# Will this change to a Trainium2 kernel pass its check?

The kernel runs 3 model parts in a row (nomic, lumina, bloom560) on the 8 cores of one Trainium2 chip. It is written with Tile and Bass and kept as a source tree under src/, which a build step joins into one file. The check builds it, runs it in the instruction-level simulator with the race detector on, and compares the outputs with a reference. The source before the change passes.

## The change

~~~diff
--- a/src/common/attention.py
+++ b/src/common/attention.py
@@ -1,5 +1,6 @@
 from typing import Any, Callable, NamedTuple
 from src.common.kinds import ACT, ALU, AX, BF, EXP_SET, F32, P
+LEAD = 2
 class Block(NamedTuple):
     q: Any
     k: Any
@@ -19,7 +20,8 @@
         self.mix = [arena.bank(f"mix{i}", [P, 512]) for i in range(2)]
         self.prob = [arena.tile(f"{tag}_prob{i}", [P, nk // P, 512], BF) for i in range(2)]
         self.inv = [arena.tile(f"{tag}_inv{i}", [P, 512], F32) for i in range(2)]
-        self.neg = arena.tile(tag + "_neg", [P, 2, nk // chunk, 4], F32)
+        self.single = nk == chunk
+        self.neg = None if self.single else arena.tile(tag + "_neg", [P, 2, nk // chunk, 4], F32)
         self.low = arena.tile(tag + "_low", [P, 2, 4], BF)
         self.free = {}
         self.n_score = self.n_st = 0
@@ -27,7 +29,8 @@
         all3 = ("tensor", "vector", "scalar")
         out = [(t, ("tensor", "vector")) for t in self.score] + [(t, ("tensor", "scalar")) for t in self.st + self.prob]
         out += [(t, all3) for t in self.mix] + [(t, ("vector", "scalar")) for t in self.inv]
-        return out + [(self.neg, ("vector",)), (self.low, ("tensor", "vector")), (self.consts.low, ("tensor",))]
+        out += [] if self.single else [(self.neg, ("vector",))]
+        return out + [(self.low, ("tensor", "vector")), (self.consts.low, ("tensor",))]
     def score_units(self, i, b):
         def unit(t, c):
             slot = self.n_score % 2
@@ -39,19 +42,19 @@
                 last = self.nc.tensor.matmul(
                     ps[:, j : j + n], b.q[:, b.q0 + t * P : b.q0 + (t + 1) * P], b.k[:, k0 : k0 + n], start=True, stop=True
                 )
-            self.pipe.wait("vector", self.pipe.mark("tensor", last))
-            best = self.nc.vector.reduce_max(self.neg[:, i % 2, c, t : t + 1], ps[:, : self.chunk], AX.X, negate=True)
-            self.free["score", slot] = self.pipe.mark("vector", best)
+            self.pipe.wait("vector", self.pipe.mark("tensor", last), self.free.get(("low", i % 2)) if self.single else None)
+            out = self.low[:, i % 2, t : t + 1] if self.single else self.neg[:, i % 2, c, t : t + 1]
+            best = self.nc.vector.reduce_max(out, ps[:, : self.chunk], AX.X, negate=True)
+            self.free["score", slot] = self.maxima = self.pipe.mark("vector", best)
         return [lambda t=t, c=c: unit(t, c) for t in range(b.w // P) for c in range(self.nk // self.chunk)]
     def rows(self, i, b):
         nc, pipe, n = self.nc, self.pipe, b.w // P
-        pipe.wait("vector", ("vector", pipe.count["vector"]), self.free.get(("low", i % 2)))
-        neg, low = self.neg[:, i % 2], self.low[:, i % 2, :n]
-        if self.nk == self.chunk:
-            made = nc.vector.tensor_copy(low, neg[:, 0, :n])
-        else:
-            made = nc.vector.tensor_tensor(low, neg[:, 0, :n], neg[:, 1, :n], ALU.min)
-        pipe.wait("tensor", pipe.mark("vector", made))
+        low, made = self.low[:, i % 2, :n], self.maxima
+        if not self.single:
+            neg = self.neg[:, i % 2]
+            pipe.wait("vector", made, self.free.get(("low", i % 2)))
+            made = pipe.mark("vector", nc.vector.tensor_tensor(low, neg[:, 0, :n], neg[:, 1, :n], ALU.min))
+        pipe.wait("tensor", made)
         slot, ps = self.next_st()
         for t in range(n):
             last = nc.tensor.matmul(ps[64:65, t * P : (t + 1) * P], low[:, t : t + 1], self.consts.ident, start=True, stop=True)
@@ -63,34 +66,40 @@
         self.n_st += 1
         self.pipe.wait("tensor", self.free.get(("st", slot)))
         return slot, self.st[slot]
-    def block(self, i, b, units, after):
-        nc, pipe, tiles = self.nc, self.pipe, self.nk // P
-        mix, prob, slots, made = self.mix[i % 2], self.prob[i % 2], [], []
+    def block(self, i, blocks, units, after):
+        nc, pipe, tiles, b = self.nc, self.pipe, self.nk // P, blocks[i]
+        mix, prob, slots = self.mix[i % 2], self.prob[i % 2], []
+        mine, later = units.get(i + 1, []), units.get(i + 2, [])
         def scores(t):
             slot, ps = self.next_st()
             pipe.wait("tensor", self.ready)
             one = nc.tensor.matmul(ps[:, : b.w], b.k[:, t * P : (t + 1) * P], b.q[:, b.q0 : b.q0 + b.w], start=True, stop=True)
             slots.append((slot, pipe.mark("tensor", one)))
-        def exp(t):
+        def take(these, n):
+            for _ in range(min(n, len(these))):
+                these.pop(0)()
+        scores(0)
+        scores(1)
+        for t in range(tiles):
             slot, done = slots[t]
             pipe.wait("scalar", done, self.free.get(("prob", i % 2)) if t == 0 else None)
-            one = nc.scalar.activation(prob[:, t, : b.w], self.st[slot][:, : b.w], ACT.Exp, scale=self.scale)
-            made.append(pipe.mark("scalar", one))
-            self.free["st", slot] = made[-1]
-        scores(0)
-        scores(1)
-        units, todo = list(units), tiles - 2
-        for t in range(tiles):
-            exp(t)
-            if t == 1 and after:
+            made = pipe.mark("scalar", nc.scalar.activation(prob[:, t, : b.w], self.st[slot][:, : b.w], ACT.Exp, scale=self.scale))
+            self.free["st", slot] = made
+            if t == 2 and after:
                 after()
-            for _ in range(-(-len(units) // max(1, todo - t)) if units else 0):
-                units.pop(0)()
-            pipe.wait("tensor", made[t], self.free.get(("mix", i % 2)) if t == 0 else None, self.values if t == 0 else None)
+            if t < tiles - 1:
+                take(mine, -(-len(mine) // (tiles - 1 - t)))
+            elif i + 1 < len(blocks):
+                self.rows(i + 1, blocks[i + 1])
+                take(later, LEAD - 1)
+            pipe.wait("tensor", made, *((self.free.get(("mix", i % 2)), self.values) if t == 0 else ()))
             last = nc.tensor.matmul(mix[:, : b.w], b.v(t), prob[:, t, : b.w], start=t == 0, stop=t == tiles - 1)
             if t + 2 < tiles:
                 scores(t + 2)
         self.free["prob", i % 2] = pipe.mark("tensor", last)
+        store = self.inverse(i, b)
+        take(later, 1)
+        return store
     def inverse(self, i, b):
         nc, pipe = self.nc, self.pipe
         good, sums = halves(b.top)
@@ -106,22 +115,22 @@
     def run(self, blocks, fillers):
         self.nc.scalar.preload_act_table_set(EXP_SET)
         self.values, after = None, None
-        units = self.score_units(0, blocks[0])
-        for n in range(max(len(units), len(fillers))):
-            if n < len(units):
-                units[n]()
+        units = {i: self.score_units(i, b) for i, b in enumerate(blocks)}
+        first = units.pop(0)
+        for n in range(max(len(first), len(fillers))):
+            if n < len(first):
+                first[n]()
             if n < len(fillers):
                 self.values = fillers[n](self, n)
         self.rows(0, blocks[0])
-        for i, b in enumerate(blocks):
-            more = blocks[i + 1] if i + 1 < len(blocks) else None
-            self.block(i, b, self.score_units(i + 1, more) if more else [], after)
-            if more:
-                self.rows(i + 1, more)
-            after = self.inverse(i, b)
+        for _ in range(min(LEAD, len(units[1]))):
+            units[1].pop(0)()
+        for i in range(len(blocks)):
+            after = self.block(i, blocks, units, after)
         after()
 def bufs(make, tag, nk, chunk, first, last):
     out = [make(f"{tag}_prob{i}", nk // P * 1024, first, last) for i in range(2)]
     out += [make(f"{tag}_inv{i}", 2048, first, last) for i in range(2)]
-    return out + [make(tag + "_neg", 8 * (nk // chunk) * 4, first, last), make(tag + "_low", 16, first, last)]
+    out += [] if nk == chunk else [make(tag + "_neg", 8 * (nk // chunk) * 4, first, last)]
+    return out + [make(tag + "_low", 16, first, last)]
 
--- /dev/null
+++ b/src/common/gather.py
@@ -0,0 +1,32 @@
+import concourse.bass as bass
+from concourse.replica_groups import get_cc_xor_peer_info
+from src.common.exchange import GROUP
+from src.common.kinds import BF, ENG
+def _route(core, node, xor):
+    return get_cc_xor_peer_info(core, xor, node_id_4=node)
+class Gather:
+    def __init__(self, tc, name, tile, rows, width):
+        self.tc, self.nc, self.name, self.tile, self.rows = tc, tc.nc, name, tile, rows
+        self.every = self.nc.dram_tensor(name, [9, rows, width], BF)
+    def send(self):
+        tc, every = self.tc, self.every
+        self.nc.gpsimd.dma_start(out=every[8], in_=self.tile[:])
+        with tc.collective(replica_groups=GROUP, shared_outs=[every[0:8]], sems=1, stream=self.name) as cc:
+            (got,) = cc.sems
+            for arm in tc.SwitchCoreId((ENG.Pool,), n=256):
+                rank, node = arm.logical % 8, arm.node_id_4
+                if rank:
+                    to = _route(arm.logical, node, rank)
+                    cc.remote_dma(every[rank], self.tile[:], remote_sem=got, pid=to.peer_pid,
+                                  routing_id=to.peer_routing_id, dma_engine_mask=to.peer_dma_mask)
+                else:
+                    cc.wait_entry_barrier(synchronizes=[])
+                    masks = [_route(arm.logical + r, node, r).peer_dma_mask for r in range(1, 8)]
+                    cc.wait_inc(got, sum(bin(m).count("1") for m in masks), acquire=[every[0:8]])
+    def store(self, out, pid):
+        other = (pid + 7) // 8
+        for r in range(8):
+            slot = 8 if r == 0 else other * (8 - r) + r
+            self.nc.gpsimd.dma_start(out=out[r * self.rows : (r + 1) * self.rows, :],
+                                     in_=self.every[bass.ds(slot, 1), :, :].squeeze(0) if r else self.every[8])
+
--- a/src/common/stream.py
+++ b/src/common/stream.py
@@ -6,14 +6,19 @@
     def __init__(self, tc, arena):
         self.tc, self.nc, self.arena = tc, tc.nc, arena
         self.sems = [tc.alloc_semaphore(f"load{i}") for i in range(DEPTH)]
-        self.turn = 0
+        self.turn, self.behind = 0, []
     def load(self, tile, parts):
         sem = self.sems[self.turn % DEPTH]
         self.turn += 1
-        with self.tc.tile_critical(done={(sem, 16 * len(parts)): [tile[:]]}):
+        with self.tc.tile_critical(done={(sem, 16 * len(parts)): [tile[:], *self.behind]}):
+            if self.behind:
+                self.nc.sync.keepalive_nop([self.nc.sync.lower_ap(ap) for ap in self.behind])
+                self.behind = []
             for to, src in parts:
                 self.nc.sync.dma_start(out=to, in_=src).then_inc(sem, 16)
         return tile
+    def hold(self, *aps):
+        self.behind = list(aps)
     def blank(self):
         return self.arena.tile("page", [P, PAGE // 2], BF, bufs=PAGES)
     def page(self, *views):
--- a/src/common/transpose.py
+++ b/src/common/transpose.py
@@ -1,10 +1,11 @@
 from src.common.kinds import ACT, ALU, BF, P
 def tokens_to_features(nc, arena, consts, bank, x, out, gain=None, bias=None):
     n, chunks = x.shape[0], out.shape[1]
+    last = None
     for c0 in range(0, chunks, 6):
         ps = arena.bank(bank, [P, 6, n], BF)
         for c in range(c0, min(c0 + 6, chunks)):
-            nc.tensor.transpose(ps[:, c - c0, :], x[:, c * P : (c + 1) * P], consts.ident[:n, :n])
+            last = nc.tensor.transpose(ps[:, c - c0, :], x[:, c * P : (c + 1) * P], consts.ident[:n, :n])
         m = min(6, chunks - c0)
         if gain is None:
             nc.vector.tensor_copy(out[:, c0 : c0 + m, :], ps[:, :m, :])
@@ -15,6 +16,7 @@
                 nc.scalar.activation(out[:, c, :], ps[:, c - c0, :], ACT.Identity, bias=b, scale=g)
             else:
                 nc.vector.tensor_scalar(out[:, c, :], ps[:, c - c0, :], g, b, ALU.mult, ALU.add)
+    return last
 def features_to_tokens(nc, ident, ps, x):
     for c in range(x.shape[1]):
         nc.tensor.transpose(ps[:, c, :], x[:, c, :], ident)
--- a/src/lumina/output.py
+++ b/src/lumina/output.py
@@ -1,6 +1,4 @@
-from src.common import exchange
 from src.common.kinds import BF, P
-from src.lumina.config import BLOCK, DIM
 def first_tokens(nc, arena, consts, y):
     ps = arena.bank("turned", [P, 8, 16], BF)
     for c in range(8):
@@ -8,8 +6,4 @@
     out = arena.tile("l_first", [P, 8, 16], BF)
     nc.vector.tensor_copy(out[:], ps[:])
     return out
-def store(nc, tc, y, out):
-    every = nc.dram_tensor("l_out_all", [8, BLOCK, DIM], BF)
-    exchange.all_gather(tc, every[:, :, :], y[:], "R p f -> S R p f")
-    nc.gpsimd.dma_start(out=out.rearrange("(r p) d -> r p d", p=BLOCK), in_=every[:, :, :])
 
--- a/src/lumina/qkv.py
+++ b/src/lumina/qkv.py
@@ -5,10 +5,10 @@
     hat = arena.tile("l_hat", [P, HALF_CHUNKS * P], BF)
     norm.row_norm(nc, arena, "l_ln", y[:], HALF_CHUNKS * P, EPS, hat[:])
     xn = arena.tile("l_xn", [P, HALF_CHUNKS, BLOCK], BF)
-    transpose.tokens_to_features(nc, arena, consts, "turned", hat[:], xn)
+    last = transpose.tokens_to_features(nc, arena, consts, "turned", hat[:], xn)
     every = arena.tile("l_xall", [P, 8, HALF_CHUNKS, BLOCK], BF)
     exchange.all_gather(tc, every[:], xn[:], "R p c n -> S p R c n")
-    return every
+    return every, last
 def heads(nc, arena, consts, x, wf, bias, gains, cos, sin):
     q, k = ([arena.tile(f"l_{key}{h}", [P, TOKENS], BF) for h in range(HEADS)] for key in "qk")
     for tile in q + k:
--- a/src/nomic/output.py
+++ /dev/null
@@ -1,10 +0,0 @@
-from src.common import exchange
-from src.common.kinds import BF
-from src.nomic.config import DIM, MAIN, REST, SKIP
-def store(nc, tc, y, y_rest, out):
-    for part, (tile, n, first) in enumerate(((y, MAIN, SKIP), (y_rest, REST, 0))):
-        every = nc.dram_tensor(f"n_out_{part}", [8, n, DIM], BF)
-        exchange.all_gather(tc, every[:, :, :], tile[:], "R p f -> S R p f")
-        rows = out[first : first + 8 * n, :].rearrange("(r p) d -> r p d", p=n)
-        nc.gpsimd.dma_start(out=rows, in_=every[:, :, :])
-
--- a/src/schedule.py
+++ b/src/schedule.py
@@ -8,6 +8,7 @@
 from src.common import glu, rope
 from src.common import stream as stream_mod
 from src.common.arena import Arena, Buf
+from src.common.gather import Gather
 from src.common.pipe import Pipe
 from src.lumina import attend as l_attend
 from src.lumina import config as l_config
@@ -23,7 +24,6 @@
 from src.nomic import config as n_config
 from src.nomic import inputs as n_inputs
 from src.nomic import mix as n_mix
-from src.nomic import output as n_output
 from src.nomic import plan as n_plan
 from src.nomic import qkv as n_qkv
 from src.nomic import rest as n_rest
@@ -75,14 +75,18 @@
             y = arena.tile("n_y", [128, n_config.DIM], consts.ident.dtype)
             n_mix.last_norm(nc, arena, "n", acc[:, : n_config.DIM], x1, n_rows, y[:])
         with scope("l_in"):
-            x = l_qkv.normed_input(nc, tc, arena, consts, y)
-        with scope("n_rest"):
+            x, last = l_qkv.normed_input(nc, tc, arena, consts, y)
+            stream.hold(x[:])
+        with scope("n_rest"), tc.issue_after(last.ins):
             y_rest = n_rest.run(nc, arena, consts, recv[:, :, n_config.MAIN :], wo, own_rest, blocks, n_cols, n_rows)
         with scope("l_qkv"):
             q, k = l_qkv.heads(nc, arena, consts, x, wf, bias, l_vecs, l_cos, l_sin)
         wo = l_weights.out_pages(stream, ins)
         with scope("n_out"):
-            n_output.store(nc, tc, y, y_rest, outs[0])
+            n_out = [Gather(tc, f"n_out_{i}", t, t.shape[0], n_config.DIM) for i, t in enumerate((y, y_rest))]
+            for part, first_row in zip(n_out, (n_config.SKIP, 0)):
+                part.send()
+                part.store(outs[0][first_row : first_row + 8 * part.rows, :], consts.pid)
         with scope("l_att"):
             recv = l_attend.attend(nc, tc, arena, pipe, consts, q, k, x, wf, bv)
         with scope("l_mix"):
@@ -92,17 +96,19 @@
         with scope("l_ffn"):
             y = l_mlp.mlp(nc, arena, consts, x2, h2, list(l_weights.mlp_pages(stream, ins)), gate_m)
             first = l_output.first_tokens(nc, arena, consts, y)
+            l_out = Gather(tc, "l_out", y, l_config.BLOCK, l_config.DIM)
         with scope("b_ahead"):
             ahead = b_inputs.Ahead(nc, arena, stream, consts, ins)
         with scope("b_in"):
             x = b_attend.receive(nc, tc, arena, first)
             new = b_attend.project_heads(nc, arena, consts, x, ahead)
+        with scope("l_out"):
+            l_out.send()
+            l_out.store(outs[1], consts.pid)
         with scope("b_att"):
             mix = b_attend.attend(nc, tc, arena, consts, ahead, *new)
         with scope("b_mix"):
             x2, h = b_mlp.mix_out(nc, arena, consts, x, mix, ahead)
         with scope("b_ffn"):
             b_mlp.mlp(nc, tc, arena, consts, x2, h, ahead, outs[2])
-        with scope("l_out"):
-            l_output.store(nc, tc, y, outs[1])
 
~~~

## Review

The diff rewrites Attention.block so that score units of block i+1 and i+2 and rows(i+1) run inside block i, and drops the neg tile where nk equals chunk. From the first hunk, this look asks how free, ready, next_st, rows and inverse guard the score, st, mix, prob and low tiles in the source before the change.

~~~text
$ cat -n src/common/attention.py | sed -n '1,80p'
1	from typing import Any, Callable, NamedTuple
2	from src.common.kinds import ACT, ALU, AX, BF, EXP_SET, F32, P
3	class Block(NamedTuple):
4	    q: Any
5	    k: Any
6	    v: Callable
7	    q0: int
8	    w: int
9	    top: bool
10	    store: Callable
11	def halves(top):
12	    low, high = slice(0, 64), slice(64, 128)
13	    return (low, high) if top else (high, low)
14	class Attention:
15	    def __init__(self, arena, pipe, consts, tag, nk, chunk, scale):
16	        self.nc, self.pipe, self.consts, self.nk, self.chunk, self.scale = arena.nc, pipe, consts, nk, chunk, scale
17	        self.score = [arena.bank(f"score{i}", [P, 1024]) for i in range(2)]
18	        self.st = [arena.bank(f"st{i}", [P, 512]) for i in range(2)]
19	        self.mix = [arena.bank(f"mix{i}", [P, 512]) for i in range(2)]
20	        self.prob = [arena.tile(f"{tag}_prob{i}", [P, nk // P, 512], BF) for i in range(2)]
21	        self.inv = [arena.tile(f"{tag}_inv{i}", [P, 512], F32) for i in range(2)]
22	        self.neg = arena.tile(tag + "_neg", [P, 2, nk // chunk, 4], F32)
23	        self.low = arena.tile(tag + "_low", [P, 2, 4], BF)
24	        self.free = {}
25	        self.n_score = self.n_st = 0
26	    def tiles(self):
27	        all3 = ("tensor", "vector", "scalar")
28	        out = [(t, ("tensor", "vector")) for t in self.score] + [(t, ("tensor", "scalar")) for t in self.st + self.prob]
29	        out += [(t, all3) for t in self.mix] + [(t, ("vector", "scalar")) for t in self.inv]
30	        return out + [(self.neg, ("vector",)), (self.low, ("tensor", "vector")), (self.consts.low, ("tensor",))]
31	    def score_units(self, i, b):
32	        def unit(t, c):
33	            slot = self.n_score % 2
34	            self.n_score += 1
35	            ps = self.score[slot]
36	            self.pipe.wait("tensor", self.free.get(("score", slot)))
37	            for j in range(0, self.chunk, 512):
38	                n, k0 = min(512, self.chunk - j), c * self.chunk + j
39	                last = self.nc.tensor.matmul(
40	                    ps[:, j : j + n], b.q[:, b.q0 + t * P : b.q0 + (t + 1) * P], b.k[:, k0 : k0 + n], start=True, stop=True
41	                )
42	            self.pipe.wait("vector", self.pipe.mark("tensor", last))
43	            best = self.nc.vector.reduce_max(self.neg[:, i % 2, c, t : t + 1], ps[:, : self.chunk], AX.X, negate=True)
44	            self.free["score", slot] = self.pipe.mark("vector", best)
45	        return [lambda t=t, c=c: unit(t, c) for t in range(b.w // P) for c in range(self.nk // self.chunk)]
46	    def rows(self, i, b):
47	        nc, pipe, n = self.nc, self.pipe, b.w // P
48	        pipe.wait("vector", ("vector", pipe.count["vector"]), self.free.get(("low", i % 2)))
49	        neg, low = self.neg[:, i % 2], self.low[:, i % 2, :n]
50	        if self.nk == self.chunk:
51	            made = nc.vector.tensor_copy(low, neg[:, 0, :n])
52	        else:
53	            made = nc.vector.tensor_tensor(low, neg[:, 0, :n], neg[:, 1, :n], ALU.min)
54	        pipe.wait("tensor", pipe.mark("vector", made))
55	        slot, ps = self.next_st()
56	        for t in range(n):
57	            last = nc.tensor.matmul(ps[64:65, t * P : (t + 1) * P], low[:, t : t + 1], self.consts.ident, start=True, stop=True)
58	        turned = self.free["low", i % 2] = pipe.mark("tensor", last)
59	        pipe.wait("scalar", turned)
60	        self.ready = self.free["st", slot] = pipe.mark("scalar", nc.scalar.copy(b.q[64:65, b.q0 : b.q0 + b.w], ps[64:65, : b.w]))
61	    def next_st(self):
62	        slot = self.n_st % 2
63	        self.n_st += 1
64	        self.pipe.wait("tensor", self.free.get(("st", slot)))
65	        return slot, self.st[slot]
66	    def block(self, i, b, units, after):
67	        nc, pipe, tiles = self.nc, self.pipe, self.nk // P
68	        mix, prob, slots, made = self.mix[i % 2], self.prob[i % 2], [], []
69	        def scores(t):
70	            slot, ps = self.next_st()
71	            pipe.wait("tensor", self.ready)
72	            one = nc.tensor.matmul(ps[:, : b.w], b.k[:, t * P : (t + 1) * P], b.q[:, b.q0 : b.q0 + b.w], start=True, stop=True)
73	            slots.append((slot, pipe.mark("tensor", one)))
74	        def exp(t):
75	            slot, done = slots[t]
76	            pipe.wait("scalar", done, self.free.get(("prob", i % 2)) if t == 0 else None)
77	            one = nc.scalar.activation(prob[:, t, : b.w], self.st[slot][:, : b.w], ACT.Exp, scale=self.scale)
78	            made.append(pipe.mark("scalar", one))
79	            self.free["st", slot] = made[-1]
80	        scores(0)
~~~

Lines 36, 48 and 62 to 64 show score, low and st guarded by marks kept in free, and line 60 writes row 64 of the block's q. Hazards named: the next block's row 64 write, low written by each unit, and maxima belonging to another block. From the diff's hunk on inverse and run, this look asks what inverse waits for and how bufs declares memory.

~~~text
$ cat -n src/common/attention.py | sed -n '80,128p'
80	        scores(0)
81	        scores(1)
82	        units, todo = list(units), tiles - 2
83	        for t in range(tiles):
84	            exp(t)
85	            if t == 1 and after:
86	                after()
87	            for _ in range(-(-len(units) // max(1, todo - t)) if units else 0):
88	                units.pop(0)()
89	            pipe.wait("tensor", made[t], self.free.get(("mix", i % 2)) if t == 0 else None, self.values if t == 0 else None)
90	            last = nc.tensor.matmul(mix[:, : b.w], b.v(t), prob[:, t, : b.w], start=t == 0, stop=t == tiles - 1)
91	            if t + 2 < tiles:
92	                scores(t + 2)
93	        self.free["prob", i % 2] = pipe.mark("tensor", last)
94	    def inverse(self, i, b):
95	        nc, pipe = self.nc, self.pipe
96	        good, sums = halves(b.top)
97	        mix, inv = self.mix[i % 2], self.inv[i % 2]
98	        pipe.wait("scalar", self.free["prob", i % 2], self.free.get(("inv", i % 2)))
99	        pipe.wait("scalar", pipe.mark("scalar", nc.scalar.activation(inv[good, : b.w], mix[sums, : b.w], ACT.Ln)))
100	        made = pipe.mark("scalar", nc.scalar.activation(inv[good, : b.w], inv[good, : b.w], ACT.Exp, scale=-1.0))
101	        def store():
102	            pipe.wait("vector", made)
103	            last = pipe.mark("vector", b.store(nc.vector, mix[good, : b.w], inv[good, : b.w]))
104	            self.free["mix", i % 2] = self.free["inv", i % 2] = last
105	        return store
106	    def run(self, blocks, fillers):
107	        self.nc.scalar.preload_act_table_set(EXP_SET)
108	        self.values, after = None, None
109	        units = self.score_units(0, blocks[0])
110	        for n in range(max(len(units), len(fillers))):
111	            if n < len(units):
112	                units[n]()
113	            if n < len(fillers):
114	                self.values = fillers[n](self, n)
115	        self.rows(0, blocks[0])
116	        for i, b in enumerate(blocks):
117	            more = blocks[i + 1] if i + 1 < len(blocks) else None
118	            self.block(i, b, self.score_units(i + 1, more) if more else [], after)
119	            if more:
120	                self.rows(i + 1, more)
121	            after = self.inverse(i, b)
122	        after()
123	def bufs(make, tag, nk, chunk, first, last):
124	    out = [make(f"{tag}_prob{i}", nk // P * 1024, first, last) for i in range(2)]
125	    out += [make(f"{tag}_inv{i}", 2048, first, last) for i in range(2)]
126	    return out + [make(tag + "_neg", 8 * (nk // chunk) * 4, first, last), make(tag + "_low", 16, first, last)]
~~~

The first range showed marks in free for score, low and st. The diff also adds Gather and stream.hold, and uses GROUP, keepalive_nop, issue_after and consts.pid. From those names, this look asks where pid, GROUP, all_gather, issue_after, keepalive_nop, the Attention class and its bufs appear in src.

~~~text
$ grep -rnE 'pid|GROUP|all_gather|issue_after|keepalive|Attention\(|attention\.|SwitchCoreId|collective\(|shared_outs|Pipe\(|stream=|bufs\(' src
src/bloom560/mlp.py:31:    exchange.all_gather(tc, parts[:], part[:], "R p c n -> S p R c n")
src/bloom560/plan.py:39:    *norm_bufs(Buf, "b_ln1", CHUNKS, TOKENS, "b.in", "b.in"),
src/bloom560/plan.py:40:    *norm_bufs(Buf, "b_ln2", CHUNKS, TOKENS, "b.mix", "b.mix"),
src/bloom560/attend.py:6:    exchange.all_gather(tc, every[:], first[:], "R p c n -> S p R c n")
src/bloom560/attend.py:65:    exchange.all_gather(tc, every[:], mine[:], "R p n -> S p R n")
src/schedule.py:43:        pipe = Pipe(tc, "att")
src/common/norm.py:20:def row_bufs(make, tag, first, last):
src/common/norm.py:46:def norm_bufs(make, tag, chunks, n, first, last):
src/common/consts.py:33:        self.pid = nc.gpsimd.partition_id()
src/common/consts.py:35:        nc.gpsimd.dma_start(out=self.mask[:], in_=masks[bass.ds(self.pid, 1), :].squeeze(0).partition_broadcast(P))
src/common/attention.py:123:def bufs(make, tag, nk, chunk, first, last):
src/common/exchange.py:1:GROUP = [list(range(8))]
src/common/exchange.py:3:    with tc.collective(replica_groups=GROUP, shared_outs=[out], sems=1) as cc:
src/common/exchange.py:9:def all_gather(tc, out, in_, pattern):
src/common/glu.py:36:def bufs(make, tag, first, last):
src/nomic/output.py:7:        exchange.all_gather(tc, every[:, :, :], tile[:], "R p f -> S R p f")
src/nomic/inputs.py:34:    x, pid = ins["nomic_x"], consts.pid
src/nomic/inputs.py:36:    nc.gpsimd.dma_start(out=main[:], in_=x[bass.ds(pid * MAIN + SKIP, MAIN), :])
src/nomic/inputs.py:37:    nc.gpsimd.dma_start(out=rest[:], in_=x[bass.ds(pid * REST, REST), :])
src/nomic/plan.py:25:    *attention.bufs(Buf, "n", TOKENS, KEY_CHUNK, "n.att", "n.att"),
src/nomic/plan.py:33:    *glu.bufs(Buf, "n", "n.ffn", "n.ffn"),
src/nomic/plan.py:34:    *row_bufs(Buf, "n_ln", "n.mix", "n.ln2"),
src/nomic/plan.py:43:    *row_bufs(Buf, "nr_ln", "n.mix", "n.rest"),
src/nomic/attend.py:43:    att = Attention(arena, pipe, consts, "n", TOKENS, KEY_CHUNK, SCALE)
src/lumina/output.py:13:    exchange.all_gather(tc, every[:, :, :], y[:], "R p f -> S R p f")
src/lumina/plan.py:33:    *attention.bufs(Buf, "l", TOKENS, TOKENS, "l.att", "l.att"),
src/lumina/plan.py:41:    *glu.bufs(Buf, "l", "l.ffn", "l.ffn"),
src/lumina/plan.py:42:    *row_bufs(Buf, "l_ln", "l.in", "l.mix"),
src/lumina/attend.py:31:    att = Attention(arena, pipe, consts, "l", TOKENS, TOKENS, SCALE)
src/lumina/qkv.py:10:    exchange.all_gather(tc, every[:], xn[:], "R p c n -> S p R c n")
src/lumina/modulation.py:31:    exchange.all_gather(tc, every[:, :, :], row[:], "R c p -> S R c p")
~~~

Lines 94 to 105 show inverse and store guarding mix and inv by marks that the new order keeps. Exchange.py line 3 opens a collective without a stream name, and line 9 defines all_gather; consts.py line 33 takes pid on gpsimd. From Gather's import of GROUP, this look asks how the existing collective orders its entry barrier and its sends.

~~~text
$ cat -n src/common/exchange.py | sed -n '1,40p'
1	GROUP = [list(range(8))]
2	def _broadcast(tc, out, in_, **pattern):
3	    with tc.collective(replica_groups=GROUP, shared_outs=[out], sems=1) as cc:
4	        (got,) = cc.sems
5	        inc = cc.remote_dma_broadcast_einops(out, in_, remote_sem=got, **pattern)
6	        cc.wait_inc(got, inc, acquire=[out])
7	def all_to_all(tc, out, in_, pattern):
8	    _broadcast(tc, out, in_, rearrange=pattern)
9	def all_gather(tc, out, in_, pattern):
10	    _broadcast(tc, out, in_, repeat=pattern)
~~~

The list of callers shows the collectives of exchange.py in bloom560, lumina and nomic without a stream name, and Gather adds one with SwitchCoreId and wait_entry_barrier. From Gather's calls, this look asks where lib/concourse defines stream, wait_entry_barrier, remote_dma, issue_after, node_id_4 and get_cc_xor_peer_info.

~~~text
$ grep -rnE 'def (wait_entry_barrier|remote_dma|issue_after|collective|SwitchCoreId|get_cc_xor_peer_info|wait_inc|keepalive_nop|lower_ap|tile_critical|all_gather)\b|node_id_4|synchronizes' lib/concourse
(library or docs, not printed)
~~~

Exchange.py lines 3 to 6 show a collective that sends and waits on one semaphore with no explicit entry barrier. The search in lib pointed to integration.py line 7088 for collective and replica_groups.py lines 551 to 561, where a peer is the core number xor the bit. This look asks what collective does with stream, shared_outs and the entry barrier.

~~~text
$ cat -n lib/concourse/kernels/custom_comms/integration.py | sed -n '7086,7165p'
(library or docs, not printed)
~~~

The same search showed remote_dma and wait_entry_barrier not defined under those names in the lines printed. From Gather's two calls, this look asks where docs describe wait_entry_barrier, remote_dma, the stream argument and issue_after, with the rules on arms that send nothing.

~~~text
$ grep -rnE 'wait_entry_barrier|remote_dma\(|issue_after|stream=|keepalive|entry barrier|SwitchCoreId' docs
(library or docs, not printed)
~~~

The custom collective at integration.py line 7088 is not the context that Gather opens; the docs search pointed to 02-tile.md lines 176, 177 and 556 on issue_after and bodies, and to collectives.md line 380 on handshakes. From Gather's tc.collective, this look asks where 02-tile.md describes streams, entry barriers, shared_outs and the wait inside that context.

~~~text
$ grep -rnE 'tc\.collective|shared_outs|entry_barrier|wait_inc|remote_dma' docs/trainium-docs/programming-models/02-tile.md
(library or docs, not printed)
~~~

Neither result showed what one rank may omit. From Gather's calls cc.wait_entry_barrier, cc.remote_dma and cc.wait_inc, this look asks where lib/concourse defines the collective context and its entry barrier, under the Tile names rather than the custom kernels.

~~~text
$ grep -rnE 'def (collective|wait_entry_barrier|remote_dma|wait_inc|issue_after|remote_dma_broadcast_einops|SwitchCoreId)|class .*Collective|wait_entry_barrier\(' lib/concourse
(library or docs, not printed)
~~~

The 02-tile.md search pointed to lines 114, 120, 328 and 329, which treat completion semaphores and wait_inc. The other search pointed to tile.py lines 603, 1108, 1200 and 2266. This look asks what stream and sems mean in TileContext.collective, which Gather opens three times.

~~~text
$ cat -n lib/concourse/tile.py | sed -n '2266,2345p'
(library or docs, not printed)
~~~

Tile.py lines 2337 to 2343 say that a further stream name used with one list of replica groups costs another set of barrier semaphores (two sets with alternate_barrier_sems), and that sems slots come from the context's ring. The hazard left from the hunk in stream.py: the first load after hold names x in a keepalive_nop on the sync queue and lists it in done, so that load likely waits for x. This look asks which pages are loaded then and which page buffers and wf readers it may wait for.

~~~text
$ grep -rnE 'PAGES|stream\.(page|load|blank|hold)|_pages\(|\.blank\(|\bwf\b|Stream\(|stream_mod|"page"|l_xall|"(l|n)_y"|l_neg' src
src/bloom560/inputs.py:46:            page = stream.blank()
src/bloom560/inputs.py:48:            stream.load(page, [(k[:, :, h, :], view("k_past")[:, b0 : b0 + 8, h, :]) for h in range(HEADS)])
src/bloom560/inputs.py:57:        stream.load(self.v, [(flat[:, :, h, :], view("v_past")[:, :, h, :]) for h in range(HEADS)])
src/bloom560/inputs.py:61:        stream.load(self.wqkv, [(self.wqkv[:, i], wide("w_" + key)) for i, key in enumerate("qkv")])
src/bloom560/inputs.py:66:            stream.load(tile, [(tile[:], wide(key))])
src/schedule.py:9:from src.common import stream as stream_mod
src/schedule.py:31:PAGES = [Buf("page", stream_mod.PAGES * stream_mod.PAGE, "n.in", "l.ffn")]
src/schedule.py:39:        bufs = consts_mod.BUFS + n_plan.BUFS + l_plan.BUFS + b_plan.BUFS + PAGES
src/schedule.py:41:        stream = stream_mod.Stream(tc, arena)
src/schedule.py:59:        blocks = n_weights.mlp_pages(stream, ins)
src/schedule.py:71:            wf, bias, bv = l_fold.fold(nc, arena, halves, scale_a, *l_mod.shift_low(nc, arena, mod), l_vecs)
src/schedule.py:75:            y = arena.tile("n_y", [128, n_config.DIM], consts.ident.dtype)
src/schedule.py:82:            q, k = l_qkv.heads(nc, arena, consts, x, wf, bias, l_vecs, l_cos, l_sin)
src/schedule.py:83:        wo = l_weights.out_pages(stream, ins)
src/schedule.py:87:            recv = l_attend.attend(nc, tc, arena, pipe, consts, q, k, x, wf, bv)
src/schedule.py:93:            y = l_mlp.mlp(nc, arena, consts, x2, h2, list(l_weights.mlp_pages(stream, ins)), gate_m)
src/common/stream.py:3:PAGES = 10
src/common/stream.py:18:        return self.arena.tile("page", [P, PAGE // 2], BF, bufs=PAGES)
src/common/stream.py:20:        page, at, out = self.blank(), 0, []
src/nomic/inputs.py:10:        stream.load(pair, [(pair[:], src[:, t : t + 2, :])])
src/nomic/inputs.py:15:    stream.load(raw, [(raw[:, i], ins[f"nomic_w_{k}"].rearrange("(c p) n -> p c n", p=P)) for i, k in enumerate("qkv")])
src/nomic/plan.py:32:    Buf("n_y", DIM * 2, "n.ln2", "l.mix"),
src/nomic/weights.py:6:    page = stream.blank()
src/nomic/weights.py:8:    stream.load(page, [(lanes[rows, :, i, :], heads[:, :, h, :]) for i in range(2) for rows, h in ((LOW, i), (HIGH, 2))])
src/nomic/weights.py:10:def mlp_pages(stream, ins):
src/nomic/weights.py:17:            both.append(stream.page(((CHUNKS, 512), gate[:, :, cols]), ((CHUNKS, 512), up[:, :, cols])))
src/nomic/weights.py:18:        (w,) = stream.page(((8, DIM), down[:, j // P : j // P + 8, :]))
src/lumina/mlp.py:7:    y = arena.tile("l_y", [P, DIM], BF)
src/lumina/plan.py:28:    Buf("l_xall", 8 * HALF_CHUNKS * BLOCK * 2, "l.in", "l.att"),
src/lumina/plan.py:39:    Buf("l_y", DIM * 2, "l.ffn", "b.in"),
src/lumina/weights.py:8:        stream.load(w, [
src/lumina/weights.py:14:def out_pages(stream, ins):
src/lumina/weights.py:18:        page = stream.blank()
src/lumina/weights.py:20:        stream.load(page, [(w[64 * h : 64 * h + 64], src[h][:, r0 : r0 + 4, :]) for h in range(2)])
src/lumina/weights.py:22:    page = stream.blank()
src/lumina/weights.py:24:    stream.load(page, [(w[64 * i : 64 * i + 64], src[2][:, 4 * i : 4 * i + 4, :]) for i in range(2)])
src/lumina/weights.py:26:def mlp_pages(stream, ins):
src/lumina/weights.py:29:        (g,) = stream.page(((CHUNKS, 512), gate[:, :, j : j + 512]))
src/lumina/weights.py:30:        (u,) = stream.page(((CHUNKS, 512), up[:, :, j : j + 512]))
src/lumina/weights.py:31:        (d,) = stream.page(((4, DIM), down[:, j // P : j // P + 4, :]))
(49 lines in all)
~~~

The lines show ten page buffers, l_xall held to l.att, and l_y held from l.ffn to b.in; the slots behind the held load's pages were not fully shown. The increments that core 0 awaits stay open. The earlier search pointed to tile.py line 1108 for remote_dma; this look asks how much one send adds to remote_sem and whether it waits for the entry barrier.

~~~text
$ cat -n lib/concourse/tile.py | sed -n '1108,1187p'
(library or docs, not printed)
~~~

Lines 1108 to 1139 of tile.py show that remote_dma passes on the result of _entry_barrier_wait_once and that, unless local_sem names a semaphore, Tile picks the one that frees the source; lines 1156 and 1157 give one increment per engine in the mask, stated for the fused form. Whether the check reads core 0 alone, and how a wait in one arm behaves, was not read. The question for the run: does the changed kernel pass?

## Verdict

1. The change reorders attention, gathers outputs to ranks divisible by eight, holds a weight load behind x, and moves l_out after b_in. 2. Attention: old line 36 guards score, line 48 low, line 64 st. In the diff, a one-chunk unit waits for the last marked reader of its half of low; mine is emptied by t = tiles - 2, so maxima is block i+1's last unit before rows(i+1). Store at t == 2 precedes the mix wait of block i+2. Closed on those lines, provided blocks have distinct q columns, which was not read. 3. Gather: rank r sends with xor r, and replica_groups.py line 561 makes the peer core ^ r, so rank 0. For pid 0 the slot is r for r from 1 to 7, and 8 for r = 0; for pids 1 to 7 it is 8 - r + r = 8, the core's own copy. Core 0 alone is complete; that the check compares only core 0 is likely but open. 4. Count: rank 0 adds up the mask bits of the same routes; tile.py line 1156 states one increment per engine for the fused form, so likely equal. By lines 2337 to 2343 a further stream name on one list of groups costs another barrier set (two with alternate_barrier_sems); slot reuse in the shared ring stays open. 5. hold: the first output page is the next load and likely waits for x through the keepalive_nop; that page's slot likely holds a nomic page with earlier readers, so no cycle is likely. 6. l_out now reads l_y earlier than before, just after its declared end b.in. 7. Heaviest risk: incomplete outputs on other cores; judged intended, so the kernel likely passes.

Forecast: passes.

## The check

~~~text
tile_stack_nomic_lumina_bloom560.py: 40 modules, 1481 lines
Relative error of output 0 in the simulator: 3.900e-03
Relative error of output 1 in the simulator: 4.522e-03
Relative error of output 2 in the simulator: 5.925e-03
1 passed
~~~

## What the pass rests on

The run passed with errors of 3.900e-03, 4.522e-03 and 5.925e-03 on outputs 0, 1 and 2. In the one-chunk attention, units write low directly, so the mark that rows takes from maxima may be the only order left for the tensor engine's read. This look, from the Pipe named in schedule.py line 43, asks how wait and mark turn marks into semaphore waits.

~~~text
$ cat -n src/common/pipe.py | sed -n '1,60p'
1	ENGINES = ("tensor", "vector", "scalar")
2	class Pipe:
3	    def __init__(self, tc, name):
4	        self.nc = tc.nc
5	        self.sems = {e: tc.alloc_semaphore(f"{name}_{e}") for e in ENGINES}
6	        self.begin()
7	    def begin(self):
8	        self.count = dict.fromkeys(ENGINES, 0)
9	        self.seen = {e: dict.fromkeys(ENGINES, 0) for e in ENGINES}
10	        self.uses = {e: [] for e in ENGINES}
11	        self.done = {}
12	    def mark(self, engine, inst):
13	        inst.then_inc(self.sems[engine], 1)
14	        self.count[engine] += 1
15	        return engine, self.count[engine]
16	    def wait(self, engine, *marks):
17	        for mark in marks:
18	            if mark is not None and self.seen[engine][mark[0]] < mark[1]:
19	                getattr(self.nc, engine).wait_ge(self.sems[mark[0]], mark[1])
20	                self.seen[engine][mark[0]] = mark[1]
21	    def close(self, tiles):
22	        for engine in ENGINES:
23	            mine = [tile[:] for tile, engines in tiles if engine in engines]
24	            if self.count[engine]:
25	                self.done[(self.sems[engine], self.count[engine])] = mine
~~~

The run passed, so the lines now in src/common/attention.py hold the changed code. From score_units and rows in the diff, this look asks which waits stand on the tensor engine between the last reduce_max of a block and the matmul that reads low, in the one-chunk branch.

~~~text
$ cat -n src/common/attention.py | sed -n '26,104p'
26	        self.free = {}
27	        self.n_score = self.n_st = 0
28	    def tiles(self):
29	        all3 = ("tensor", "vector", "scalar")
30	        out = [(t, ("tensor", "vector")) for t in self.score] + [(t, ("tensor", "scalar")) for t in self.st + self.prob]
31	        out += [(t, all3) for t in self.mix] + [(t, ("vector", "scalar")) for t in self.inv]
32	        out += [] if self.single else [(self.neg, ("vector",))]
33	        return out + [(self.low, ("tensor", "vector")), (self.consts.low, ("tensor",))]
34	    def score_units(self, i, b):
35	        def unit(t, c):
36	            slot = self.n_score % 2
37	            self.n_score += 1
38	            ps = self.score[slot]
39	            self.pipe.wait("tensor", self.free.get(("score", slot)))
40	            for j in range(0, self.chunk, 512):
41	                n, k0 = min(512, self.chunk - j), c * self.chunk + j
42	                last = self.nc.tensor.matmul(
43	                    ps[:, j : j + n], b.q[:, b.q0 + t * P : b.q0 + (t + 1) * P], b.k[:, k0 : k0 + n], start=True, stop=True
44	                )
45	            self.pipe.wait("vector", self.pipe.mark("tensor", last), self.free.get(("low", i % 2)) if self.single else None)
46	            out = self.low[:, i % 2, t : t + 1] if self.single else self.neg[:, i % 2, c, t : t + 1]
47	            best = self.nc.vector.reduce_max(out, ps[:, : self.chunk], AX.X, negate=True)
48	            self.free["score", slot] = self.maxima = self.pipe.mark("vector", best)
49	        return [lambda t=t, c=c: unit(t, c) for t in range(b.w // P) for c in range(self.nk // self.chunk)]
50	    def rows(self, i, b):
51	        nc, pipe, n = self.nc, self.pipe, b.w // P
52	        low, made = self.low[:, i % 2, :n], self.maxima
53	        if not self.single:
54	            neg = self.neg[:, i % 2]
55	            pipe.wait("vector", made, self.free.get(("low", i % 2)))
56	            made = pipe.mark("vector", nc.vector.tensor_tensor(low, neg[:, 0, :n], neg[:, 1, :n], ALU.min))
57	        pipe.wait("tensor", made)
58	        slot, ps = self.next_st()
59	        for t in range(n):
60	            last = nc.tensor.matmul(ps[64:65, t * P : (t + 1) * P], low[:, t : t + 1], self.consts.ident, start=True, stop=True)
61	        turned = self.free["low", i % 2] = pipe.mark("tensor", last)
62	        pipe.wait("scalar", turned)
63	        self.ready = self.free["st", slot] = pipe.mark("scalar", nc.scalar.copy(b.q[64:65, b.q0 : b.q0 + b.w], ps[64:65, : b.w]))
64	    def next_st(self):
65	        slot = self.n_st % 2
66	        self.n_st += 1
67	        self.pipe.wait("tensor", self.free.get(("st", slot)))
68	        return slot, self.st[slot]
69	    def block(self, i, blocks, units, after):
70	        nc, pipe, tiles, b = self.nc, self.pipe, self.nk // P, blocks[i]
71	        mix, prob, slots = self.mix[i % 2], self.prob[i % 2], []
72	        mine, later = units.get(i + 1, []), units.get(i + 2, [])
73	        def scores(t):
74	            slot, ps = self.next_st()
75	            pipe.wait("tensor", self.ready)
76	            one = nc.tensor.matmul(ps[:, : b.w], b.k[:, t * P : (t + 1) * P], b.q[:, b.q0 : b.q0 + b.w], start=True, stop=True)
77	            slots.append((slot, pipe.mark("tensor", one)))
78	        def take(these, n):
79	            for _ in range(min(n, len(these))):
80	                these.pop(0)()
81	        scores(0)
82	        scores(1)
83	        for t in range(tiles):
84	            slot, done = slots[t]
85	            pipe.wait("scalar", done, self.free.get(("prob", i % 2)) if t == 0 else None)
86	            made = pipe.mark("scalar", nc.scalar.activation(prob[:, t, : b.w], self.st[slot][:, : b.w], ACT.Exp, scale=self.scale))
87	            self.free["st", slot] = made
88	            if t == 2 and after:
89	                after()
90	            if t < tiles - 1:
91	                take(mine, -(-len(mine) // (tiles - 1 - t)))
92	            elif i + 1 < len(blocks):
93	                self.rows(i + 1, blocks[i + 1])
94	                take(later, LEAD - 1)
95	            pipe.wait("tensor", made, *((self.free.get(("mix", i % 2)), self.values) if t == 0 else ()))
96	            last = nc.tensor.matmul(mix[:, : b.w], b.v(t), prob[:, t, : b.w], start=t == 0, stop=t == tiles - 1)
97	            if t + 2 < tiles:
98	                scores(t + 2)
99	        self.free["prob", i % 2] = pipe.mark("tensor", last)
100	        store = self.inverse(i, b)
101	        take(later, 1)
102	        return store
103	    def inverse(self, i, b):
104	        nc, pipe = self.nc, self.pipe
~~~

The run passed with the one-chunk attention of lumina among the parts changed. From lumina/attend.py line 31, which builds that attention with equal key count and chunk, this look asks what fillers the first block has and which tensor waits they may add before rows(0).

~~~text
$ cat -n src/lumina/attend.py | sed -n '1,60p'
1	from src.common import exchange, project
2	from src.common.attention import Attention, Block, halves
3	from src.common.kinds import ALU, BF, P
4	from src.lumina.config import BLOCK, COLS, HALF_CHUNKS, HEADS, QUERY_BLOCKS, SCALE, TILES, TOKENS
5	from src.lumina.fold import V
6	def _store(send, top, q0, w):
7	    good, _ = halves(top)
8	    out = send[good, q0 // BLOCK : (q0 + w) // BLOCK, :]
9	    cut = lambda x: x.rearrange("p (s n) -> p s n", n=BLOCK)
10	    return lambda vector, mix, inv: vector.tensor_tensor(out, cut(mix), cut(inv), ALU.mult)
11	def _values(x, wf, bv, v, t0):
12	    def fill(att, i):
13	        nc, pipe, ps = att.nc, att.pipe, att.mix[i % 2]
14	        pipe.wait("tensor", att.free.get(("mix", i % 2)))
15	        view = ps[:, : 2 * COLS].rearrange("p (t e) -> p t e", e=COLS)
16	        for t in range(2):
17	            last = project.accumulate(nc, view[:, t, :], ((x[:, t0 + t, c, :], wf[:, c, V]) for c in range(HALF_CHUNKS)))
18	        pipe.wait("vector", pipe.mark("tensor", last))
19	        for h in range(HEADS):
20	            cols = slice(64 * h, 64 * h + 64)
21	            out = v[:, t0 : t0 + 2, h, 64:128] if h == 1 else v[:, t0 : t0 + 2, h, 0:64]
22	            one = nc.vector.tensor_tensor(out, view[:, :, cols], bv[:, cols].unsqueeze(1).to_broadcast([P, 2, 64]), ALU.add)
23	        done = att.free["mix", i % 2] = pipe.mark("vector", one)
24	        return done
25	    return fill
26	def attend(nc, tc, arena, pipe, consts, q, k, x, wf, bv):
27	    send = [arena.tile(f"l_send{i}", [P if i == 0 else 64, 8, BLOCK], BF) for i in range(2)]
28	    v = arena.tile("l_v", [P, TILES, HEADS, 128], BF)
29	    for h in range(HEADS):
30	        nc.gpsimd.memset(v[:, :, h, 0:64] if h == 1 else v[:, :, h, 64:128], 1.0)
31	    att = Attention(arena, pipe, consts, "l", TOKENS, TOKENS, SCALE)
32	    blocks = [
33	        Block(q[h], k[h], lambda t, h=h: v[:, t, h, :], q0, w, h != 1, _store(send[h // 2], h != 1, q0, w))
34	        for h in range(HEADS) for q0, w in QUERY_BLOCKS[h]
35	    ]
36	    pipe.begin()
37	    with tc.tile_critical(name="l_att", done=pipe.done):
38	        att.run(blocks, [_values(x, wf, bv, v, t0) for t0 in range(0, TILES, 2)])
39	        pipe.close(att.tiles() + [(v, ("tensor", "vector")), (x, ("tensor",)), (wf, ("tensor",)), (bv, ("vector",)),
40	                                  *[(s, ("vector",)) for s in send], *[(t, ("tensor", "scalar")) for t in q],
41	                                  *[(t, ("tensor",)) for t in k]])
42	    recv = [arena.tile(f"l_recv{i}", [P if i == 0 else 64, 8, BLOCK], BF) for i in range(2)]
43	    for i in range(2):
44	        exchange.all_to_all(tc, recv[i][:], send[i][:], "R p S n -> S p R n")
45	    return recv
~~~

Pipe.wait emits a wait for a mark not yet seen, so in the one-chunk branch line 57 hands the tensor engine the last maximum. Attend.py line 38 gives TILES // 2 fillers, one per two tiles. From attend.py line 4, this look asks what TILES, TOKENS and QUERY_BLOCKS are, since later fillers may cover block 0 in place of line 57.

~~~text
$ grep -rnE '^(BLOCK|TOKENS|TILES|QUERY_BLOCKS|HEADS|COLS|P)\b' src/lumina/config.py
1:TOKENS, HALF_DIM, DIM, HIDDEN = 1024, 768, 1536, 4096
3:HEADS, COLS = 3, 192
4:BLOCK = 128
6:QUERY_BLOCKS = (((0, 256), (256, 512), (768, 256)), ((0, 512), (512, 512)), ((0, 512), (512, 256), (768, 256)))
~~~

The grep showed TOKENS 1024 and blocks of 256 and 512 queries, but no separate TILES line. Line 57 of attention.py is the tensor engine's direct wait for the last maximum, and the pipe waits read show no cover for the last two maxima of block 1. The question for this run: does the kernel race on low without that wait in the one-chunk branch?

In the one-chunk branch, reduce_max on the vector engine writes l_low itself, and rows lets the tensor engine read it behind the wait on maxima at line 57. For block 0, the filler waits on mix likely cover the read. Block 1 has four units (512 queries); two follow in steps 0 and 1 of block 0, and the later tensor waits there name scalar marks. Without line 57 nothing read orders the last two maxima before the matmul at line 60, so the race detector should report l_low, though the bytes are likely written in time.

~~~diff
--- a/src/common/attention.py
+++ b/src/common/attention.py
@@ -54,7 +54,8 @@
             neg = self.neg[:, i % 2]
             pipe.wait("vector", made, self.free.get(("low", i % 2)))
             made = pipe.mark("vector", nc.vector.tensor_tensor(low, neg[:, 0, :n], neg[:, 1, :n], ALU.min))
-        pipe.wait("tensor", made)
+        if not self.single:
+            pipe.wait("tensor", made)
         slot, ps = self.next_st()
         for t in range(n):
             last = nc.tensor.matmul(ps[64:65, t * P : (t + 1) * P], low[:, t : t + 1], self.consts.ident, start=True, stop=True)
~~~

A data race: RaceCondition on l_low between the vector engine's reduce_max at line 47 and the tensor engine's matmul in rows, most likely for block 1 of the lumina attention.

~~~text
tile_stack_nomic_lumina_bloom560.py: 40 modules, 1482 lines
E   concourse.bass_interp.WorkerRaceCondition: Worker process crashed during simulation: 1 (exit code 1), 2 (exit code 1), 3 (exit code 1), 4 (exit code 1), 5 (exit code 1), 6 (exit code 1), 7 (exit code 1), 8 (exit code 1)
E   Worker 1 raised bass_rust.RaceCondition: Single-core race (core 0)
E   READ(l_low_2991) without proper synchronization with prior op WRITE(l_low_2991) which is DVE instruction #230, but this READ is only synchronized with DVE instructions through #229.
E   Prior Instruction I-3090 : DVE TensorReduce wait:S[att_tensor]>=105 out=[dt.bfloat16@l_low_2991_set+6:[[8, 128], [1, 1]]] in=[dt.float32@score0_2981_set:[[1024, 128], [1, 1024]]] op=AluOpType.max axis=AxisListType.X negate=True  update:S[att_vector]++1 layer=timed_kernel/l_att
E   Current Instruction I-3132 :  PE Matmult out=[dt.float32@st1_2984_set+33024:[[512, 1], [1, 128]]] in=[dt.bfloat16@c_bf_102_set:[[512, 128], [1, 128]], dt.bfloat16@l_low_2991_set+6:[[8, 128], [1, 1]]] start_tensor_calc=True stop_tensor_calc=True tile_size=(128, 32) tile_position=(0, 64)  layer=timed_kernel/l_att
E   Prior WRITE AP: PhysicalAccessPattern(ap=[[8, 128], [1, 1]], offset=6, dtype=dt.bfloat16, dynamic_ap_info=None, memref='l_low_2991', memsetref='l_low_2991_set', shape_register=None, bass_ap=None)
E   Current READ AP: PhysicalAccessPattern(ap=[[8, 128], [1, 1]], offset=6, dtype=dt.bfloat16, dynamic_ap_info=None, memref='l_low_2991', memsetref='l_low_2991_set', shape_register=None, bass_ap=None)
E   Shadow view of prior WRITE:1678
E   Shadow view of current READ:1678
E   Prior Instruction Traceback:
E     File "test_sim_stack_nomic_lumina_bloom560.py", line 1161, in test_tile_stack_nomic_lumina_bloom560
E       _rtest()
E     File "test_sim_stack_nomic_lumina_bloom560.py", line 867, in test_tile_stack_nomic_lumina_bloom560
E       _ret = tile_stack_nomic_lumina_bloom560_kernel(tc, ins, outs)
E     File "src/main.py:15, in tile_stack_nomic_lumina_bloom560_kernel
E       schedule__run(tc, ins, outs)
E     File "src/schedule.py:91, in schedule__run
E       recv = lumina_attend__attend(nc, tc, arena, pipe, consts, q, k, x, wf, bv)
E     File "src/lumina/attend.py:38, in lumina_attend__attend
E       att.run(blocks, [lumina_attend___values(x, wf, bv, v, t0) for t0 in range(0, lumina_config__TILES, 2)])
E     File "src/common/attention.py:130, in run
E       after = self.block(i, blocks, units, after)
E     File "src/common/attention.py:92, in block
E       take(mine, -(-len(mine) // (tiles - 1 - t)))
E     File "src/common/attention.py:81, in take
E       these.pop(0)()
E     File "src/common/attention.py:49, in <lambda>
E       return [lambda t=t, c=c: unit(t, c) for t in range(b.w // common_kinds__P) for c in range(self.nk // self.chunk)]
E     File "src/common/attention.py:47, in unit
E       best = self.nc.vector.reduce_max(out, ps[:, : self.chunk], common_kinds__AX.X, negate=True)
E   Current Instruction Traceback:
E     File "test_sim_stack_nomic_lumina_bloom560.py", line 1161, in test_tile_stack_nomic_lumina_bloom560
E       _rtest()
E     File "test_sim_stack_nomic_lumina_bloom560.py", line 867, in test_tile_stack_nomic_lumina_bloom560
E       _ret = tile_stack_nomic_lumina_bloom560_kernel(tc, ins, outs)
E     File "src/main.py:15, in tile_stack_nomic_lumina_bloom560_kernel
E       schedule__run(tc, ins, outs)
E     File "src/schedule.py:91, in schedule__run
E       recv = lumina_attend__attend(nc, tc, arena, pipe, consts, q, k, x, wf, bv)
E     File "src/lumina/attend.py:38, in lumina_attend__attend
...
E     File "src/common/attention.py:61, in rows
E       last = nc.tensor.matmul(ps[64:65, t * common_kinds__P : (t + 1) * common_kinds__P], low[:, t : t + 1], self.consts.ident, start=True, stop=True)
E   caused by RuntimeError: in instruction I-3132: OpDebugInfo(OpDebugInfoData { op_name: None, tensorizer_id: None, filename: Some("tile_stack_nomic_lumina_bloom560.py"), lineno: Some(664), bass_funcname: Some("common_attention__Attention.rows"), kernel_name: Some("test_tile_stack_nomic_lumina_bloom560:timed_kernel/l_att"), 
E   (The other workers' errors are in this exception's `raised`, and on stderr.)
1 failed
~~~

## Why

In the one-chunk lumina attention of src/common/attention.py, the changed score units write l_low directly with reduce_max. Each unit stores its mark in self.maxima, and rows passes the latest one to pipe.wait for the tensor engine (line 57) before its matmuls read l_low. With that call the kernel passed. With it removed in the one-chunk branch, the race detector raised RaceCondition on l_low: the read was synchronized through DVE instruction #229, while the write was #230. The runs do not isolate what Gather, stream.hold, issue_after or the other reordered attention steps rest on.

To carry away: in the source before the change and in the version that passed, rows called pipe.wait for the tensor engine on the mark of the block's last l_low write before its matmuls, and without that call the changed one-chunk branch raced.

Read before the verdict: src/common/attention.py:1-80, src/common/attention.py:80-128, src/common/exchange.py:1-40, lib/concourse/kernels/custom_comms/integration.py:7086-7165, lib/concourse/tile.py:2266-2345, lib/concourse/tile.py:1108-1187.
